# Will this change to a Trainium2 kernel pass its check?

The kernel runs 3 model parts in a row (internlm, longf, tinymoe) on the 8 cores of one Trainium2 chip. It is written with Tile and Bass and kept as a source tree under src/, which a build step joins into one file. The check builds it, runs it in the instruction-level simulator with the race detector on, and compares the outputs with a reference. The source before the change passes.

## The change

~~~diff
--- a/src/internlm/config.py
+++ b/src/internlm/config.py
@@ -13,12 +13,7 @@
 CHUNKS = 2
 ANGLE_PARTS = (range(1), range(1, TILES))
 READ = 768
-NEAR_COLUMNS = READ // 8
 FAR_COLUMNS = (WIDTH - READ) // 8
-BOTH = FAR_COLUMNS + NEAR_COLUMNS
-PACK = TILES * FAR_COLUMNS + NEAR_COLUMNS
 OWN = (TILES - 1) * ROWS
-BANK_OWNERS = 3
-def spot(i):
-    return slice(BOTH + (i - 1) * FAR_COLUMNS, BOTH + i * FAR_COLUMNS) if i else slice(0, BOTH)
+SPOT = 32
 
--- a/src/internlm/loads.py
+++ b/src/internlm/loads.py
@@ -1,7 +1,7 @@
 import concourse.bass as bass
 from src.common.stream import Load
 from src.common.types import P
-from src.internlm.config import ANGLE_PARTS, CHUNKS, READ, ROWS, STEPS, TILES, WEIGHTS
+from src.internlm.config import ANGLE_PARTS, CHUNKS, FAR_COLUMNS, QUERIES, READ, ROWS, STEPS, TILES, WEIGHTS
 def projection_loads(k, plan, c, weights):
     size = STEPS // CHUNKS
     for w in weights:
@@ -25,8 +25,13 @@
     yield from angle_loads(k, plan, 1)
     yield from x[3:]
 def output_loads(k, plan, core):
-    yield Load(plan.w_o, plan.w_o[:], k.ins["internlm_w_o"][:, :].rearrange("(g p) n -> p g n", p=P))
-    for i in range(1, TILES):
-        mine = plan.x_rows[(i - 1) * ROWS : i * ROWS, :]
+    w = k.ins["internlm_w_o"]
+    heads = w[bass.ds(core * (QUERIES * P), QUERIES * P), 0:READ].rearrange("(g p) n -> p g n", p=P)
+    yield Load(plan.w_near, plan.w_near[:], heads)
+    for i in range(TILES):
+        mine = plan.x_rows[i * ROWS : (i + 1) * ROWS, :]
         yield Load(plan.x_rows, mine, k.ins["internlm_x"][bass.ds(core * ROWS + i * P, ROWS), 0:READ])
+def far_loads(k, plan, core):
+    src = k.ins["internlm_w_o"][:, bass.ds(core * FAR_COLUMNS + READ, FAR_COLUMNS)].rearrange("(r g p) n -> p r g n", g=QUERIES, p=P)
+    yield Load(plan.w_far, plan.w_far[:], src, "gpsimd")
 
--- a/src/internlm/output.py
+++ b/src/internlm/output.py
@@ -1,64 +1,55 @@
 from src.common import rows
 from src.common.evac import copy
 from src.common.first import on_first
-from src.common.norms import add_parts
 from src.common.pe import chain
-from src.common.types import ALU, CORES, ENGINE, F32, P
-from src.internlm.config import BANK_OWNERS, BOTH, FAR_COLUMNS, NEAR_COLUMNS, OWN, QUERIES, READ, ROWS, TILES, spot
+from src.common.types import CORES, ENGINE, F32, P
+from src.internlm.config import FAR_COLUMNS, OWN, QUERIES, READ, ROWS, SPOT, TILES
 HALVES = rows.columns(0, READ, READ // 2)
-FAR, FIRST = slice(0, FAR_COLUMNS), slice(FAR_COLUMNS, BOTH)
-def share(k, banks, plan, i, columns):
-    bank = banks.take("share", [P, columns.stop - columns.start], F32)
-    chain(k.nc, bank[:], [(plan.mixed[i][:, g, :], plan.w_o[:, g, columns]) for g in range(QUERIES)])
-    return bank[:]
 def near_part(k, link, plan, i, engines=("act", "dve")):
     part = plan.near_part.take()
     for columns, engine in zip(HALVES, engines):
-        copy(k.nc, engine, part[:, columns], share(k, k.parts, plan, i, columns))
+        bank = (k.parts if i else k.far).take("share", [P, READ // 2], F32)
+        chain(k.nc, bank[:], [(plan.mixed[i][:, g, :], plan.w_near[:, g, columns]) for g in range(QUERIES)])
+        copy(k.nc, engine, part[:, columns], bank[:])
     rows.scatter(link, plan.near_parts[i][:], part[:])
+def own_rows(plan, i):
+    return plan.y_rows[(i - 1) * SPOT : (i - 1) * SPOT + ROWS, :] if i else plan.y_first[:]
+def sum_rows(k, plan, i):
+    out, spot = own_rows(plan, i), slice((i - 1) * SPOT, (i - 1) * SPOT + ROWS) if i else slice(0, ROWS)
+    mine = k.consts.ident[: OWN + ROWS, i * ROWS : (i + 1) * ROWS]
+    for columns, engine in zip(HALVES, ("act", "dve")):
+        bank = k.flips.take("sums", [P, READ // 2], F32)[spot, :]
+        chain(k.nc, bank, [(mine, plan.x_rows[:, columns]), (k.consts.owners(), plan.near_parts[i][:, columns])])
+        copy(k.nc, engine, out[:, columns], bank)
 def near_sum(k, link, plan, i):
-    mine = k.consts.ident[:OWN, (i - 1) * ROWS : i * ROWS]
-    for columns, engine in zip(HALVES, ("act", "dve")):
-        bank = k.flips.take("sums", [ROWS, READ // 2], F32)
-        pairs = [(mine, plan.x_rows[:, columns]), (k.consts.owners(), plan.near_parts[i][:, columns])]
-        chain(k.nc, bank[:], pairs)
-        copy(k.nc, engine, plan.y_rows[i][:, columns], bank[:])
-    rows.gather(link, plan.y_near[i][:], plan.y_rows[i][:])
-def by_owners(columns, width, count):
-    for first in range(0, CORES, count):
-        owners = slice(first, min(first + count, CORES))
-        yield owners, slice(columns + owners.start * width, columns + owners.stop * width)
-def far_part(k, link, plan, i, engines=("act", "dve")):
-    part, n = plan.far_part.take(), 0
-    part = part[:] if i == 0 else part[:, :, FAR]
-    for width, first, count, mine in ((FAR_COLUMNS, READ, BANK_OWNERS, FAR), (NEAR_COLUMNS, 0, CORES // 2, FIRST))[: 2 if i == 0 else 1]:
-        for owners, columns in by_owners(first, width, count):
-            bank = share(k, k.parts if i == 1 else k.far, plan, i, columns)
-            copy(k.nc, engines[n % len(engines)], part[:, owners, mine], bank.rearrange("t (s c) -> t s c", c=width))
-            n += 1
-    link.scatter(plan.far_parts[i][:], part, "R t S c -> S t R c")
-def far_sum(k, plan, i):
-    out = plan.y_far[:, spot(i)]
-    add_parts(k.nc, out, plan.far_parts[i][:])
-    k.nc.vector.tensor_tensor(out, out, plan.x_far[:, spot(i)], ALU.add)
+    sum_rows(k, plan, i)
+    rows.gather(link, plan.y_near[i][:], own_rows(plan, i))
+def gather_heads(link, plan, i):
+    link.gather(plan.mix_all[i][:], plan.mixed[i][:], "R e g t -> S e R g t")
+def own_far(plan, i):
+    return plan.y_far[:, i * FAR_COLUMNS : (i + 1) * FAR_COLUMNS]
+def project_far(k, plan, i):
+    out = k.far.take("far", [P, FAR_COLUMNS], F32)
+    heads = [(plan.mix_all[i][:, r, g, :], plan.w_far[:, r, g, :]) for r in range(CORES) for g in range(QUERIES)]
+    chain(k.nc, out[:], [(k.consts.ident[:], own_far(plan, i)), *heads])
+    copy(k.nc, "act", own_far(plan, i), out[:])
 def send_far(link, plan):
-    plan.landed = link.to_first([plan.far[:, :, :]], [(lambda rank: plan.far[rank, :, :], plan.y_far[:])])
+    pairs = [(lambda rank: plan.far[rank, :, :], plan.y_far[:]), (lambda rank: plan.first[rank, :, :], plan.y_first[:])]
+    plan.landed = link.to_first([plan.far[:, :, :], plan.first[:, :, :]], pairs)
 def store_near(k, plan, tiles):
     def store():
         for i in tiles:
             k.nc.sync.dma_start(out=k.outs[0][i * P : (i + 1) * P, 0:READ], in_=plan.y_near[i][:])
     on_first(k.tc, store)
 def store_far(k, link, plan):
-    out, far = k.outs[0], plan.far[1:, :, :].rearrange("r p c -> p r c")
-    def others(rows, first, width):
-        return rows[:, first + width : first + CORES * width].rearrange("t (r c) -> t r c", c=width)
+    out, far, queue = k.outs[0], plan.far[1:, :, :].rearrange("r p c -> p r c"), k.nc.sync
     def store():
-        queue = k.nc.sync
+        own = plan.y_far[:].rearrange("p (i c) -> p i c", i=TILES)
+        queue.dma_start(out=out[:, READ : READ + FAR_COLUMNS].rearrange("(i p) c -> p i c", p=P), in_=own)
+        queue.dma_start(out=out[0:ROWS, 0:READ], in_=plan.y_first[:])
+        queue.dma_start(out=out[ROWS:P, 0:READ].rearrange("(r t) c -> r t c", t=ROWS), in_=plan.first[1:, :, :])
         for i in range(TILES):
-            tile = out[i * P : (i + 1) * P, :]
-            at = spot(i).start
-            for first, width, at in ((READ, FAR_COLUMNS, at), (0, NEAR_COLUMNS, at + FAR_COLUMNS))[: 1 if i else 2]:
-                queue.dma_start(out=tile[:, first : first + width], in_=plan.y_far[:, at : at + width])
-                queue.dma_start(out=others(tile, first, width), in_=far[:, :, at : at + width])
+            others = out[i * P : (i + 1) * P, READ + FAR_COLUMNS :].rearrange("t (r c) -> t r c", c=FAR_COLUMNS)
+            queue.dma_start(out=others, in_=far[:, :, i * FAR_COLUMNS : (i + 1) * FAR_COLUMNS])
     link.collect([plan.landed], store, ENGINE.SP)
 
--- a/src/internlm/plan.py
+++ b/src/internlm/plan.py
@@ -3,12 +3,10 @@
 from src.common.types import BF16, CORES, F32, P
 from src.internlm.config import (
     ANGLE_PARTS,
-    BOTH,
     CHUNKS,
     FAR_COLUMNS,
     HEAD,
     OWN,
-    PACK,
     QUERIES,
     READ,
     ROWS,
@@ -29,24 +27,26 @@
                 name, width = WEIGHTS[w]
                 self.w[c][w] = s.take(name, [P, STEPS // CHUNKS, width], BF16, "load-attn2")
         self.xT = Ring(a, "xT", [P, STEPS, P], BF16, A, 2, "attn1")
-        s = k.area(GATHERED, D + 36_864)
-        self.near_parts = {i: s.take("near_parts", [P, READ], BF16, "load-attn2") for i in tiles if i}
-        self.far_parts = [s.take("far_parts", [P, CORES, FAR_COLUMNS if i else BOTH], BF16, "load-crit2") for i in tiles]
-        self.w_o = s.take("w_o", [P, QUERIES, WIDTH], BF16, "load-crit2")
+        self.mix_all = [a.sbuf("mix_all", [P, CORES, QUERIES, P], BF16, GATHERED + 4096 * i, "load-crit2") for i in tiles]
+        s = k.area(D + 28_672, D + 36_864)
+        self.w_far = s.take("w_far", [P, CORES, QUERIES, FAR_COLUMNS], BF16, "load-crit2")
+        self.w_near = s.take("w_near", [P, QUERIES, READ], BF16, "load-crit2")
         s = k.area(Y_ALL, Y_ALL + 20_480)
         self.y_near = {i: s.take("y_near", [P, READ], BF16, "load-attn2") for i in tiles if i}
-        self.y_rows = {i: s.take("y_rows", [ROWS, READ], BF16, "attn1-ffn2") for i in tiles if i}
-        self.x_rows = s.take("x_rows", [OWN, READ], BF16, "load-attn2")
-        self.x_far = s.take("x_far", [P, PACK], BF16, "load-moe")
-        self.y_far = s.take("y_far", [P, PACK], BF16, "crit2-moe")
-        self.far = k.nc.dram_tensor("far", [CORES, P, PACK], BF16)
+        self.near_parts = {i: s.take("near_parts", [P, READ], BF16, "load-attn2") for i in tiles if i}
+        self.near_part = s.ring("near_part", [P, READ], BF16, 2, "attn1-attn2")
+        self.x_rows = s.take("x_rows", [OWN + ROWS, READ], BF16, "load-moe")
+        self.y_rows = s.take("y_rows", [P, READ], BF16, "attn1-ffn2")
+        self.y_far = s.take("y_far", [P, TILES * FAR_COLUMNS], BF16, "load-moe")
+        self.far = k.nc.dram_tensor("far", [CORES, P, TILES * FAR_COLUMNS], BF16)
+        self.first = k.nc.dram_tensor("first", [CORES, ROWS, READ], BF16)
+        self.near_parts[0] = a.sbuf("first_parts", [P, READ], BF16, GATHERED + 16_384, "moe")
+        self.y_first = a.sbuf("y_first", [ROWS, READ], BF16, GATHERED + 17_920, "moe")
         self.first_xT = a.sbuf("first_xT", [P, STEPS, P], BF16, A + 8192, "attn1-attn2")
-        self.near_part = s.ring("near_part", [P, READ], BF16, 2, "attn1-attn2")
         self.junk = Ring(a, "junk", [P, WIDTH], BF16, A + 24_576, 1, "load-attn1")
         self.xg = Ring(a, "xg", [P, WIDTH], BF16, A + 28_672, 2, "load-attn1")
         self.gain = a.sbuf("gain", [P, WIDTH], BF16, B + 25_600, "load-attn1")
         self.gain_row = a.sbuf("gain_row", [1, WIDTH], BF16, B + 29_696, "load")
-        self.far_part = Ring(a, "far_part", [P, CORES, BOTH], BF16, B + 25_600, 2, "proj1-attn2")
         s = k.area(WORK, WORK_END)
         self.angles = [
             [s.take(name, [P, len(part), HEAD // 2], BF16, "load-attn1") for name in ("cos", "sin")] for part in ANGLE_PARTS
--- a/src/internlm/tokens.py
+++ b/src/internlm/tokens.py
@@ -3,7 +3,7 @@
 from src.common.norms import inverse_root, mean_square
 from src.common.pe import flip
 from src.common.types import ALU, BF16, F32, P
-from src.internlm.config import EPS, FAR_COLUMNS, NEAR_COLUMNS, READ, STEPS, WIDTH, spot
+from src.internlm.config import EPS, FAR_COLUMNS, READ, STEPS, WIDTH
 HALF = STEPS // 2
 def spread_gain(k, plan):
     size = WIDTH // 4
@@ -25,10 +25,8 @@
     roots(k, plan, i, core)
 def roots(k, plan, i, core):
     inverse_root(k.nc, plan.root[:, i : i + 1], plan.mean_square[:, i : i + 1], EPS, k.consts.half[:])
-    mine = plan.x_far[:, spot(i)]
-    k.nc.gpsimd.tensor_copy(mine[:, :FAR_COLUMNS], plan.x[i][:, bass.ds(core * FAR_COLUMNS + READ, FAR_COLUMNS)])
-    if i == 0:
-        k.nc.gpsimd.tensor_copy(mine[:, FAR_COLUMNS:], plan.x[i][:, bass.ds(core * NEAR_COLUMNS, NEAR_COLUMNS)])
+    mine = plan.y_far[:, i * FAR_COLUMNS : (i + 1) * FAR_COLUMNS]
+    k.nc.gpsimd.tensor_copy(mine, plan.x[i][:, bass.ds(core * FAR_COLUMNS + READ, FAR_COLUMNS)])
 def flip_tokens(k, plan, i):
     xT = plan.flipped[i] = plan.xT.take() if i else plan.first_xT
     blocks = plan.scaled[i][:].rearrange("t (p s) -> t s p", s=STEPS)
--- a/src/longf/loads.py
+++ b/src/longf/loads.py
@@ -1,6 +1,7 @@
 import concourse.bass as bass
 from src.common.stream import Load
 from src.common.types import P
+from src.internlm.output import own_rows
 from src.longf.config import FIRST_TILE, HALF, HEAD, HEADS, NORMS, OWN, ROW_DOWN, ROW_NORMS, ROW_O, ROW_QKV, ROWS_A_TILE, TILES, WORKERS
 HEAD_COLUMNS = HEADS * HEAD
 def by_step(src):
@@ -27,6 +28,6 @@
     for j in range(TILES):
         for h in range(2):
             at = h * OWN + j * ROWS_A_TILE
-            rows = before.y_rows[FIRST_TILE + j][:, h * HALF : (h + 1) * HALF]
+            rows = own_rows(before, FIRST_TILE + j)[:, h * HALF : (h + 1) * HALF]
             k.nc.sync.dma_start(out=plan.x_own[at : at + ROWS_A_TILE, :], in_=rows)
 
--- a/src/longf/plan.py
+++ b/src/longf/plan.py
@@ -60,11 +60,10 @@
         self.y = s.take("y2", [P, HALF], BF16, "ffn2-out")
         s = k.area(WEIGHTS2 + 4608, WEIGHTS2 + 13_824)
         self.part = [s.take("part2", [P, CORES, STEPS // 2, OWN], BF16, "moe") for _ in range(2)]
-        s = k.area(GATHERED, GATHERED + 6144)
+        s = k.area(GATHERED + 4096, GATHERED + 16_384)
         self.midT_all = s.take("mid2T_all", [P, CORES, STEPS, OWN], BF16, "ffn2")
-        s = k.area(D + 34_816, D + 36_864)
+        self.parts = [s.take("parts2", [P, CORES, STEPS // 2 * OWN], BF16, "ffn2") for _ in range(2)]
+        s = k.area(GATHERED + 19_456, GATHERED + 20_480)
         self.x_own = s.take("x2_own", [P, HALF], BF16, "ffn2")
         self.eighth = s.take("b_down_eighth", [P, STEPS], F32, "ffn2")
-        s = k.area(D + 28_672, D + 36_864)
-        self.parts = [s.take("parts2", [P, CORES, STEPS // 2 * OWN], BF16, "ffn2") for _ in range(2)]
 
--- a/src/main.py
+++ b/src/main.py
@@ -5,7 +5,7 @@
     columns = ("internlm_w_q", "internlm_w_k", "internlm_w_v", "longf_w_up", "tinymoe_gates")
     experts = ("tinymoe_w_gate", "tinymoe_w_up", "tinymoe_w_down")
     spec = {name: (None, EIGHT) for name in columns} | {name: (EIGHT, None, None) for name in experts}
-    return spec | {"internlm_w_o": (EIGHT, None), "longf_b_up": (EIGHT,), "longf_w_down": (EIGHT, None)}
+    return spec | {"longf_b_up": (EIGHT,), "longf_w_down": (EIGHT, None)}
 def tile_stack_internlm_longf_tinymoe_kernel(tc, ins, outs):
     with ExitStack() as stack:
         run(tc, ins, outs, stack)
--- a/src/schedule.py
+++ b/src/schedule.py
@@ -9,6 +9,7 @@
 from src.internlm import output as output1
 from src.internlm import qkv as qkv1
 from src.internlm import tokens as tokens1
+from src.internlm.config import TILES as TILES1
 from src.internlm.plan import Plan as Plan1
 from src.longf import attention as attention2
 from src.longf import loads as loads2
@@ -23,7 +24,7 @@
 from src.tinymoe import tokens as tokens3
 from src.tinymoe.pipeline import Pipeline
 from src.tinymoe.plan import Plan as Plan3
-LATER_SENDS = 8
+LATER_SENDS = 9
 class Schedule:
     def __init__(self, k):
         self.k = k
@@ -44,7 +45,8 @@
         self.load(loads1.first_loads(self.k, self.one))
         self.core, self.pool_core = self.k.nc.sync.partition_id(), self.k.nc.gpsimd.partition_id()
         one, two = self.one, self.two
-        arrivals = (*one.near_parts.values(), *one.y_near.values(), *one.far_parts, two.near_mix_all, two.near_parts, two.near_out_rows)
+        near = [t for i in range(1, TILES1) for t in (one.near_parts[i], one.y_near[i])]
+        arrivals = (*near, *one.mix_all, two.near_mix_all, two.near_parts, two.near_out_rows)
         self.connect([t[:] for t in arrivals], len(arrivals), spare=LATER_SENDS)
     def internlm(self):
         k, p = self.k, self.one
@@ -58,6 +60,7 @@
             qkv1.project(k, p, i, c, (0,), (i, c) == (0, 0), c == 1)
         return {
             "load_w_o": lambda: self.load(loads1.output_loads(k, p, self.core)),
+            "load_far": lambda: self.load(loads1.far_loads(k, p, self.pool_core)),
             "stats": lambda i: tokens1.statistics(k, p, i, self.pool_core),
             "square": lambda i, half: tokens1.square_half(k, p, i, half),
             "add_squares": lambda i: tokens1.add_squares(k, p, i, self.pool_core),
@@ -83,8 +86,9 @@
             "mix": lambda i: attention1.mix_values(k, p, i),
             "near_part": lambda i, *engines: output1.near_part(k, self.link, p, i, engines or ("act", "dve")),
             "near_sum": lambda i: output1.near_sum(k, self.link, p, i),
-            "far_part": lambda i, *engines: output1.far_part(k, self.link, p, i, engines or ("act", "dve")),
-            "far_sum": lambda i: output1.far_sum(k, p, i),
+            "heads": lambda i: output1.gather_heads(self.link, p, i),
+            "far_out": lambda i: output1.project_far(k, p, i),
+            "first_sum": lambda: output1.sum_rows(k, p, 0),
             "send_far": lambda: output1.send_far(self.link, p),
             "store_near": lambda *tiles: output1.store_near(k, p, tiles),
             "store_far": lambda: output1.store_far(k, self.link, p),
@@ -92,9 +96,10 @@
     def longf(self):
         k, p = self.k, self.two
         def own_links():
-            self.connect([t[:] for t in (p.mix_all, p.midT_all, *p.parts)], 4, "own")
+            self.connect([t[:] for t in (p.mix_all, p.midT_all, *p.parts, self.one.near_parts[0])], 5, "own")
         def last_links():
-            self.connect([p.midT_all[:], self.three.parts[:], self.three.y_all[:], self.one.far[:, :, :]], 4, "last")
+            arrivals = (p.midT_all[:], self.three.parts[:], self.three.y_all[:], self.one.far[:, :, :], self.one.first[:, :, :])
+            self.connect(arrivals, 4, "last")
         group = attention2.near_group()
         tile = attention2.tile_group
         near_steps = (
--- a/src/score.py
+++ b/src/score.py
@@ -31,8 +31,10 @@
 mix = step("mix")
 near_part = step("near_part")
 near_sum = step("near_sum")
-far_part = step("far_part")
-far_sum = step("far_sum")
+heads = step("heads")
+far_out = step("far_out")
+first_sum = step("first_sum")
+load_far = step("load_far")
 send_far = step("send_far")
 store_near = step("store_near")
 store_far = step("store_far")
@@ -75,34 +77,36 @@
 load_lower = step("load_lower")
 INTERNLM = (
     spread_gain(), wake(20), scale(0), flip(0), stats(0), load_w_o(), load_biases(), load_rows(), load_lift(1, 0),
-    kv(0, 0), scale(1), flip(1), stats(1), kv(0, 1), raise_key(), turn_key(), scale(2), load_heads(),
+    kv(0, 0), scale(1), flip(1), stats(1), kv(0, 1), raise_key(), turn_key(), scale(2), load_heads(), load_far(),
     kv(1, 0), kv(1, 1), flip_key(), flip(2), stats(2), q(1, 0), q(1, 1), scale(3), raise_heads(1), turn(1), kv(2, 0),
     flip(3), stats(3), kv(2, 1), flip_heads(1), q(2, 0), score(1), begin_weights(1), q(2, 1), raise_heads(2), end_weights(1), turn(2),
     kv(3, 0), late_consts(), kv(3, 1), flip_weights(1), scale(4), q(3, 0), flip_heads(2), mix(1), q(3, 1), raise_heads(3),
-    score(2), begin_weights(2), turn(3), near_part(1, "act", "act"), square(4, 0), flip(4), flip_heads(3), end_weights(2), score(3), near_consts(),
-    flip_weights(2, "act", "act"), begin_weights(3), kv(4, 0), mix(2), kv(4, 1), end_weights(3), flip_weights(3), near_part(2), square(4, 1), add_squares(4), mix(3), q(4, 0),
-    near_part(3), q(4, 1), raise_heads(4), turn(4),
+    score(2), begin_weights(2), turn(3), near_part(1, "act", "act"), square(4, 0), flip(4), flip_heads(3), end_weights(2), score(3),
+    near_consts(), flip_weights(2, "act", "act"), begin_weights(3), kv(4, 0), mix(2), kv(4, 1), end_weights(3), flip_weights(3), near_part(2),
+    square(4, 1), add_squares(4), mix(3), q(4, 0), near_part(3), q(4, 1), raise_heads(4), turn(4),
 )
 CROSSING = (
-    near_sum(1), wake(8), near_sum(2), wake(8), near_sum(3), mark_sent(1), load_lift(1, 1, after=1), load_lift(0, 1),
+    near_sum(1), q(0, 0), near_sum(2), q(0, 1), raise_query(), near_sum(3), heads(1), heads(2), mark_sent(1), load_lift(1, 1, after=1),
+    load_lift(0, 1),
     flip_heads(4), score(4), flip2(0), begin_weights(4), project2(0), flip2(1), flip_heads2(0), project2(1), flip_heads2(1), flip2(2),
     project2(2), flip_heads2(2),
 )
 LONGF = (
-    near_attend(0), near_attend(1), end_weights(4), near(0), flip_weights(4), near_attend(2), mix(4), near_attend(3), mark_sent(2),
+    near_attend(0), near_attend(1), near(0), wake(10), near_attend(2), near_attend(3), heads(3), mark_sent(2),
     load_lift(0, 0, after=2), load_lower(0), load_small(),
-    near_part(4), q(0, 0), q(0, 1), flip_rows(), raise_query(), turn_query(), weigh2(0),
-    near(1), flip_query(), near(2), far_part(1, "act"), near(3), near(4), wake(4), near(5), near(6), near_sum(4),
-    weigh2(1), score(0), wake(8),
-    near(7), mark_sent(3), load_lift(2, 1, after=3), load_lift(2, 0), begin_weights(0), far_part(2), end_weights(0), flip2(3), project2(3),
-    flip_weights(0), flip_heads2(3), mix(0), far_part(3), widen_gain(),
+    end_weights(4), flip_weights(4), flip_rows(), mix(4), wake(8),
+    near(1), near_part(4, "act", "act"), far_out(1), near(2), near(3), near(4), wake(4), near(5), near(6), heads(4),
+    near_sum(4), turn_query(), flip_query(), weigh2(0), wake(8),
+    near(7), mark_sent(3), load_lift(2, 1, after=3), load_lift(2, 0), far_out(2), flip2(3), project2(3), weigh2(1), flip_heads2(3),
+    score(0), far_out(3), widen_gain(),
 )
 TINYMOE = (
-    flip3(), flip_weights2(0), mix2(0), weigh2(2), flip_weights2(1), lift(0, 0), mix2(1), lift(0, 1), far_part(4), far_part(0), load_own(), links(0),
-    flip_weights2(2), weigh2(3), mix2(2), lift(0, 2), lift(0, 3), flip_weights2(3), mix2(3), own(0), load_lower(1), load_lift(3),
-    load_lower(2), lift(1, 0), scales(), far_sum(1), lift(1, 1), lift(1, 2), factors(), gate(0), lift(1, 3), gate(1), far_sum(2),
-    spread_norm(0), spread_norm(1), lower(0), far_sum(3), lift(2, 0), lift(2, 1), own(1), lift(2, 2), lift(2, 3), own(2), mark_sent(6),
-    load_lift(4, after=6), load_lower(3), load_lower(4), far_sum(4), gate(2), lower(1), far_sum(0), expert(3), own_lift(0), own_lift(1), own_lift(2),
+    flip3(), flip_weights2(0), mix2(0), begin_weights(0), weigh2(2), flip_weights2(1), lift(0, 0), mix2(1), end_weights(0), lift(0, 1),
+    flip_weights2(2), weigh2(3), mix2(2), lift(0, 2), flip_weights(0), lift(0, 3), flip_weights2(3), mix(0), heads(0), mix2(3), far_out(4),
+    load_own(), links(0), own(0), load_lower(1), load_lift(3),
+    load_lower(2), lift(1, 0), scales(), near_part(0), lift(1, 1), far_out(0), lift(1, 2), factors(), gate(0), lift(1, 3), gate(1),
+    spread_norm(0), spread_norm(1), first_sum(), lower(0), lift(2, 0), lift(2, 1), own(1), lift(2, 2), lift(2, 3), own(2), mark_sent(6),
+    load_lift(4, after=6), load_lower(3), load_lower(4), gate(2), lower(1), expert(3), own_lift(0), own_lift(1), own_lift(2),
     own_lower(0), own_lower(1), own_lower(2), own(3), own_lower(3), own_lower(4), own_lower(5), own(4), links(1), send_far(),
     store_near(1, 2, 3, 4), expert(4), own(5), store_far(), lower(4), finish(0), own(6), own(7), finish(1), finish(2),
 )
--- a/src/tinymoe/plan.py
+++ b/src/tinymoe/plan.py
@@ -19,9 +19,9 @@
             self.up.append(a.sbuf("up", [P, STEPS, HIDDEN], BF16, lift + MATRIX, lift_life))
             self.down.append(a.sbuf("down", [P, HIDDEN_STEPS, WIDTH], BF16, lower, lower_life))
         s = k.area(WORK + 2048, WORK_END - 3296)
+        self.hT = s.take("hT", [P, STEPS, TOKENS], BF16, "moe-moe2")
         self.gated = s.ring("gated", [P, HIDDEN_STEPS, TOKENS], F32, 2, "moe-moe2")
         self.lifted = s.ring("lifted", [P, HIDDEN_STEPS, TOKENS], F32, 2, "moe-moe2")
-        self.hT = s.take("hT", [P, STEPS, TOKENS], BF16, "moe-moe2")
         self.root = s.take("root3", [P, TOKENS], F32, "moe-moe2")
         self.factor = s.take("factor", [P, EXPERTS, TOKENS], F32, "moe-moe2")
         source = SOURCE_WIDTH // P
@@ -37,7 +37,7 @@
         self.gain_raw = s.take("gain3", [P, STEPS // 2, 2], BF16, "attn2-moe2")
         self.gain = s.take("gain3_wide", [P, STEPS // 2, 2], F32, "attn2-moe2")
         self.gates = s.take("gates", [TOKENS, EXPERTS], BF16, "attn2-moe2")
-        s = k.area(GATHERED + 6144, GATHERED + 20_480)
+        s = k.area(D + 28_672, D + 36_864)
         self.parts = s.take("parts3", [TOKENS, CORES, COLUMNS], BF16, "ffn2-out")
         self.y_all = s.take("y3_all", [TOKENS, CORES, COLUMNS], BF16, "ffn2-out")
         self.total = s.take("total3", [TOKENS, COLUMNS], BF16, "ffn2-out")
~~~

## Review

The change moves tiles in the regions GATHERED, D, Y_ALL and WORK and adds one send to the own link and one arrival to the last. Which files exist in src/, and where could the regions and links be defined?

~~~text
$ wc -l src/*
    1 src/NAME
  206 src/build.py
   64 src/common/arena.py
   40 src/common/consts.py
   11 src/common/evac.py
   25 src/common/exchange.py
   30 src/common/first.py
   11 src/common/memory.py
   41 src/common/norms.py
   11 src/common/order.py
   15 src/common/pe.py
   29 src/common/program.py
    7 src/common/rows.py
   15 src/common/softmax.py
   23 src/common/stream.py
   11 src/common/types.py
   41 src/internlm/attention.py
   23 src/internlm/config.py
   31 src/internlm/loads.py
   63 src/internlm/output.py
   70 src/internlm/plan.py
   44 src/internlm/qkv.py
   38 src/internlm/tokens.py
   63 src/longf/attention.py
   23 src/longf/config.py
   31 src/longf/loads.py
   72 src/longf/near.py
   71 src/longf/own.py
   19 src/longf/params.py
   69 src/longf/plan.py
   14 src/longf/qkv.py
   11 src/longf/tokens.py
   11 src/main.py
  198 src/schedule.py
  108 src/score.py
   10 src/tinymoe/config.py
   41 src/tinymoe/experts.py
   18 src/tinymoe/loads.py
   16 src/tinymoe/output.py
   37 src/tinymoe/pipeline.py
   44 src/tinymoe/plan.py
   38 src/tinymoe/tokens.py
 1744 total
~~~

The listing shows src/common/arena.py, likely holding placement, and src/internlm/plan.py the tiles. How does the arena decide which tiles share bytes, and what does it check when lives follow each other?

~~~text
$ cat -n src/common/arena.py | sed -n '1,64p'
1	from math import prod
2	from src.common.types import BYTES
3	SLOT = 36_864
4	A, B, C, D = (n * SLOT for n in range(4))
5	SMALL = 4 * SLOT
6	END = 212_800
7	BANK = 2048
8	PHASES = ("load", "attn1", "proj1", "attn2", "crit2", "ffn2", "moe", "moe2", "out")
9	def size_of(shape, dtype):
10	    return -(-prod(shape[1:]) * BYTES[dtype] // 32) * 32
11	class Arena:
12	    def __init__(self, tc, stack):
13	        self.pool = stack.enter_context(tc.sbuf_pool(name="arena", bufs=1))
14	        self.banks = stack.enter_context(tc.psum_pool(name="banks", bufs=1))
15	        self.spots = []
16	        self.count = 0
17	    def fresh(self, name):
18	        self.count += 1
19	        return f"{name}_{self.count}"
20	    def claim(self, name, at, size, life):
21	        first, last = (PHASES.index(x) for x in (life.split("-") * 2)[:2])
22	        assert at % 32 == 0 and at + size <= END, (name, at, size)
23	        for other, lo, hi, since, until in self.spots:
24	            clash = at < hi and lo < at + size and first <= until and since <= last
25	            assert not clash, f"{name} and {other} share bytes"
26	        self.spots.append((name, at, at + size, first, last))
27	    def put(self, name, shape, dtype, at):
28	        label = self.fresh(name)
29	        return self.pool.tile(list(shape), dtype, name=label, tag=label, offset=at)
30	    def sbuf(self, name, shape, dtype, at, life):
31	        self.claim(name, at, size_of(shape, dtype), life)
32	        return self.put(name, shape, dtype, at)
33	    def psum(self, name, shape, dtype, bank):
34	        assert bank + -(-prod(shape[1:]) * BYTES[dtype] // BANK) <= 8, name
35	        label = self.fresh(name)
36	        return self.banks.tile(list(shape), dtype, name=label, tag=label, offset=bank * BANK)
37	class Area:
38	    def __init__(self, arena, start, end):
39	        self.arena, self.at, self.end = arena, start, end
40	    def _room(self, name, shape, dtype, count=1):
41	        at = self.at
42	        self.at += size_of(shape, dtype) * count
43	        assert self.at <= self.end, f"{name} ends at {self.at}, past {self.end}"
44	        return at
45	    def take(self, name, shape, dtype, life):
46	        return self.arena.sbuf(name, shape, dtype, self._room(name, shape, dtype), life)
47	    def ring(self, name, shape, dtype, count, life):
48	        return Ring(self.arena, name, shape, dtype, self._room(name, shape, dtype, count), count, life)
49	class Banks:
50	    def __init__(self, arena, banks, width=1):
51	        self.arena, self.places, self.turn = arena, banks[::width], 0
52	    def take(self, name, shape, dtype):
53	        bank = self.places[self.turn % len(self.places)]
54	        self.turn += 1
55	        return self.arena.psum(name, shape, dtype, bank)
56	class Ring:
57	    def __init__(self, arena, name, shape, dtype, at, count, life):
58	        self.arena, self.name, self.shape, self.dtype, self.at, self.count, self.turn = arena, name, list(shape), dtype, at, count, 0
59	        self.size = size_of(shape, dtype)
60	        arena.claim(name, at, self.size * count, life)
61	    def take(self):
62	        at = self.at + self.size * (self.turn % self.count)
63	        self.turn += 1
64	        return self.arena.put(self.name, self.shape, self.dtype, at)
~~~

The listing names src/internlm/plan.py with 70 lines, the file that the change alters most in placement. At which offsets and with which lives do the tiles of the first layer lie before the change?

~~~text
$ cat -n src/internlm/plan.py | sed -n '1,70p'
1	from src.common.arena import A, B, C, D, Ring
2	from src.common.memory import GATHERED, WORK, WORK_END, X_OWN, Y_ALL
3	from src.common.types import BF16, CORES, F32, P
4	from src.internlm.config import (
5	    ANGLE_PARTS,
6	    BOTH,
7	    CHUNKS,
8	    FAR_COLUMNS,
9	    HEAD,
10	    OWN,
11	    PACK,
12	    QUERIES,
13	    READ,
14	    ROWS,
15	    STEPS,
16	    TILES,
17	    TURNED,
18	    WEIGHTS,
19	    WIDTH,
20	)
21	class Plan:
22	    def __init__(self, k):
23	        a = k.arena
24	        tiles = range(TILES)
25	        self.x = [a.sbuf("x", [P, WIDTH], BF16, C + 4096 * i, "load-attn2" if i == TILES - 1 else "load-attn1") for i in tiles]
26	        s, self.w = k.area(C + 20_480, C + 36_864), [[None] * len(WEIGHTS) for _ in range(CHUNKS)]
27	        for w in (1, 2, 0):
28	            for c in range(CHUNKS):
29	                name, width = WEIGHTS[w]
30	                self.w[c][w] = s.take(name, [P, STEPS // CHUNKS, width], BF16, "load-attn2")
31	        self.xT = Ring(a, "xT", [P, STEPS, P], BF16, A, 2, "attn1")
32	        s = k.area(GATHERED, D + 36_864)
33	        self.near_parts = {i: s.take("near_parts", [P, READ], BF16, "load-attn2") for i in tiles if i}
34	        self.far_parts = [s.take("far_parts", [P, CORES, FAR_COLUMNS if i else BOTH], BF16, "load-crit2") for i in tiles]
35	        self.w_o = s.take("w_o", [P, QUERIES, WIDTH], BF16, "load-crit2")
36	        s = k.area(Y_ALL, Y_ALL + 20_480)
37	        self.y_near = {i: s.take("y_near", [P, READ], BF16, "load-attn2") for i in tiles if i}
38	        self.y_rows = {i: s.take("y_rows", [ROWS, READ], BF16, "attn1-ffn2") for i in tiles if i}
39	        self.x_rows = s.take("x_rows", [OWN, READ], BF16, "load-attn2")
40	        self.x_far = s.take("x_far", [P, PACK], BF16, "load-moe")
41	        self.y_far = s.take("y_far", [P, PACK], BF16, "crit2-moe")
42	        self.far = k.nc.dram_tensor("far", [CORES, P, PACK], BF16)
43	        self.first_xT = a.sbuf("first_xT", [P, STEPS, P], BF16, A + 8192, "attn1-attn2")
44	        self.near_part = s.ring("near_part", [P, READ], BF16, 2, "attn1-attn2")
45	        self.junk = Ring(a, "junk", [P, WIDTH], BF16, A + 24_576, 1, "load-attn1")
46	        self.xg = Ring(a, "xg", [P, WIDTH], BF16, A + 28_672, 2, "load-attn1")
47	        self.gain = a.sbuf("gain", [P, WIDTH], BF16, B + 25_600, "load-attn1")
48	        self.gain_row = a.sbuf("gain_row", [1, WIDTH], BF16, B + 29_696, "load")
49	        self.far_part = Ring(a, "far_part", [P, CORES, BOTH], BF16, B + 25_600, 2, "proj1-attn2")
50	        s = k.area(WORK, WORK_END)
51	        self.angles = [
52	            [s.take(name, [P, len(part), HEAD // 2], BF16, "load-attn1") for name in ("cos", "sin")] for part in ANGLE_PARTS
53	        ]
54	        self.root = s.take("root", [P, TILES], F32, "load-attn1")
55	        self.mean_square = s.take("mean_square", [P, TILES], F32, "load-attn1")
56	        self.squares = s.take("squares", [P, 2], F32, "load-attn1")
57	        self.raw = s.ring("raw", [P, TURNED, HEAD], BF16, 1, "attn1")
58	        self.qk = s.ring("qk", [P, TURNED, HEAD], BF16, 1, "attn1")
59	        self.part = s.ring("part", [P, 2, TURNED, HEAD], BF16, 1, "attn1")
60	        self.qkT = s.take("qkT", [P, TILES, TURNED, P], BF16, "attn1")
61	        self.v = s.take("v", [P, TILES, HEAD], BF16, "attn1")
62	        self.weights = s.ring("weights", [P, TILES, P], BF16, 2, "attn1")
63	        self.weightsT = s.ring("weightsT", [P, TILES, QUERIES, P], BF16, 1, "attn1")
64	        self.small = s.ring("small", [P, 4, QUERIES], F32, 4, "attn1")
65	        self.mix = k.area(X_OWN, Y_ALL).ring("mix", [P, QUERIES, P], BF16, TILES, "attn1-attn2")
66	        self.scaled, self.flipped, self.projected, self.raws, self.heads = {}, {}, {}, {}, {}
67	        self.scores, self.scored, self.weighted, self.mixed = {}, {}, {}, {}
68	    def angles_of(self, i):
69	        part = next(n for n, tiles in enumerate(ANGLE_PARTS) if i in tiles)
70	        return [t[:, i - ANGLE_PARTS[part][0], :] for t in self.angles[part]]
~~~

The plan shows weights, weightsT and small in WORK with life attn1 and mix at X_OWN with life attn1-attn2. For tiles on shared bytes the arena compares declared lives, not the order of steps. The schedule calls self.connect with counts and spare, which likely ends in src/common/exchange.py. How are gather, scatter, to_first and collect built and what do they signal?

~~~text
$ cat -n src/common/exchange.py | sed -n '1,25p'
1	from contextlib import contextmanager
2	from src.common import first
3	from src.common.types import CHIP
4	class Exchange:
5	    def __init__(self, tc, handle, spare):
6	        self.tc, self.handle, self.used = tc, handle, spare
7	    def _send(self, out, src, **pattern):
8	        sem = self.handle.sems[self.used]
9	        self.used += 1
10	        got = self.handle.remote_dma_broadcast_einops(out, src, remote_sem=sem, **pattern)
11	        self.handle.wait_inc(sem, got, acquire=[out])
12	    def to_first(self, wholes, pairs):
13	        sem = self.handle.sems[self.used]
14	        self.used += 1
15	        return sem, first.send(self.tc, self.handle, sem, pairs), wholes
16	    def collect(self, received, store, *queues):
17	        first.collect(self.tc, self.handle, received, store, *queues)
18	    def gather(self, out, src, pattern, **sizes):
19	        self._send(out, src, repeat=pattern, sizes=sizes)
20	    def scatter(self, out, src, pattern, **sizes):
21	        self._send(out, src, rearrange=pattern, sizes=sizes)
22	@contextmanager
23	def exchange(tc, outs, sends, stream=None, spare=0):
24	    with tc.collective(replica_groups=CHIP, shared_outs=outs, sems=sends + spare, stream=stream) as handle:
25	        yield Exchange(tc, handle, spare)
~~~

The plan imports GATHERED, WORK, X_OWN and Y_ALL from src/common/memory.py. At which numbers do these regions set their limits?

~~~text
$ grep -rnE . src/common/memory.py
1:from src.common.arena import C, D, END
2:from src.common.program import CONSTANTS_END
3:WEIGHTS2 = CONSTANTS_END
4:X_OWN = WEIGHTS2 + 23_040
5:Y_ALL = X_OWN + 2560
6:BIASES = Y_ALL + 5 * 4096
7:WORK = BIASES + 1792
8:WORK_END = END
9:EARLY = C
10:LATE = C + 12_288
11:GATHERED = D + 8192
~~~

memory.py puts GATHERED at D + 8192, and exchange.py takes semaphores from index spare upwards. The first link needs 16 arrivals plus 9. The exchange file showed one wait_inc per gather or scatter with the arrival as its acquired tile. Which expert slots and WORK tiles does the third layer place, with which lives?

~~~text
$ cat -n src/tinymoe/plan.py | sed -n '1,44p'
1	from src.common.arena import A, B, C, D
2	from src.common.memory import GATHERED, WORK, WORK_END
3	from src.common.types import BF16, CORES, F32, P
4	from src.tinymoe.config import COLUMNS, EXPERTS, HIDDEN, HIDDEN_STEPS, SOURCE_WIDTH, STEPS, TOKENS, WIDTH
5	MATRIX = 12_288
6	PLACES = (
7	    (A, "crit2-moe", A + 2 * MATRIX, "attn2-moe"),
8	    (B, "load-moe", B + 2 * MATRIX, "crit2-moe"),
9	    (C + MATRIX, "ffn2-moe", C, "moe"),
10	    (A, "moe2", A + 2 * MATRIX, "moe2"),
11	    (B, "moe2", B + 2 * MATRIX, "moe2"),
12	)
13	class Plan:
14	    def __init__(self, k):
15	        a = k.arena
16	        self.gate, self.up, self.down = [], [], []
17	        for lift, lift_life, lower, lower_life in PLACES:
18	            self.gate.append(a.sbuf("gate", [P, STEPS, HIDDEN], BF16, lift, lift_life))
19	            self.up.append(a.sbuf("up", [P, STEPS, HIDDEN], BF16, lift + MATRIX, lift_life))
20	            self.down.append(a.sbuf("down", [P, HIDDEN_STEPS, WIDTH], BF16, lower, lower_life))
21	        s = k.area(WORK + 2048, WORK_END - 3296)
22	        self.gated = s.ring("gated", [P, HIDDEN_STEPS, TOKENS], F32, 2, "moe-moe2")
23	        self.lifted = s.ring("lifted", [P, HIDDEN_STEPS, TOKENS], F32, 2, "moe-moe2")
24	        self.hT = s.take("hT", [P, STEPS, TOKENS], BF16, "moe-moe2")
25	        self.root = s.take("root3", [P, TOKENS], F32, "moe-moe2")
26	        self.factor = s.take("factor", [P, EXPERTS, TOKENS], F32, "moe-moe2")
27	        source = SOURCE_WIDTH // P
28	        d = k.area(D + 3520, GATHERED)
29	        self.scale = d.take("scale3", [TOKENS, 1], F32, "moe")
30	        self.high = d.take("high", [TOKENS, 1], BF16, "moe")
31	        self.low = d.take("low", [TOKENS, 1], F32, "moe")
32	        self.scales = d.take("scales", [TOKENS, 2, TOKENS], BF16, "moe")
33	        self.yT = d.take("yT", [P, source, TOKENS], BF16, "moe-moe2")
34	        self.squares = d.take("squares", [P, source, TOKENS], BF16, "moe")
35	        self.hidden = k.area(D, D + 1536).ring("hidden3", [P, HIDDEN_STEPS, TOKENS], BF16, 2, "moe-moe2")
36	        s = k.area(WORK_END - 128, WORK_END)
37	        self.gain_raw = s.take("gain3", [P, STEPS // 2, 2], BF16, "attn2-moe2")
38	        self.gain = s.take("gain3_wide", [P, STEPS // 2, 2], F32, "attn2-moe2")
39	        self.gates = s.take("gates", [TOKENS, EXPERTS], BF16, "attn2-moe2")
40	        s = k.area(GATHERED + 6144, GATHERED + 20_480)
41	        self.parts = s.take("parts3", [TOKENS, CORES, COLUMNS], BF16, "ffn2-out")
42	        self.y_all = s.take("y3_all", [TOKENS, CORES, COLUMNS], BF16, "ffn2-out")
43	        self.total = s.take("total3", [TOKENS, COLUMNS], BF16, "ffn2-out")
44	        self.part = a.sbuf("part3", [TOKENS, WIDTH], BF16, C, "moe2-out")
~~~

The change takes banks k.parts, k.far and k.flips by name. Where are the PSUM bank sets defined?

~~~text
$ grep -rnE . src/common/program.py
1:from src.common.arena import END, SMALL, Area, Arena, Banks
2:from src.common.consts import Consts
3:from src.common.order import Marks
4:from src.common.stream import Stream
5:CONSTANTS_END = SMALL + 1376
6:class Program:
7:    def __init__(self, tc, ins, outs, stack):
8:        self.tc, self.nc, self.ins, self.outs = tc, tc.nc, ins, outs
9:        self.arena = Arena(tc, stack)
10:        self.consts = Consts(self.nc, Area(self.arena, SMALL, CONSTANTS_END))
11:        self.marks = Marks(tc)
12:        self.stream = Stream(tc, self.marks)
13:        self.flips = Banks(self.arena, [0, 1])
14:        self.spread = Banks(self.arena, [2, 3, 4, 5])
15:        self.pairs = Banks(self.arena, [2, 3])
16:        self.wide = Banks(self.arena, [2, 3, 4, 5], width=2)
17:        self.turns = Banks(self.arena, [5, 4])
18:        self.mixes = Banks(self.arena, [5])
19:        self.heads = Banks(self.arena, [7, 6])
20:        self.parts = Banks(self.arena, [4, 5])
21:        self.far = Banks(self.arena, [6, 7])
22:        self.near = Banks(self.arena, [2, 3])
23:        self.scores = Banks(self.arena, [4, 5, 0, 1, 0, 1, 0, 1, 0, 1])
24:        self.sums = Banks(self.arena, [6, 7])
25:        self.lifts = Banks(self.arena, [2, 3, 4, 5])
26:        self.lone = Banks(self.arena, [0])
27:        self.own = Banks(self.arena, [0, 4, 5])
28:    def area(self, start=CONSTANTS_END, end=END):
29:        return Area(self.arena, start, end)
~~~

The change delays mix(0). Which banks and which tiles do the first layer's attention steps take?

~~~text
$ cat -n src/internlm/attention.py | sed -n '1,41p'
1	from src.common.evac import copy
2	from src.common.pe import chain, flip
3	from src.common.softmax import exponents, normalize
4	from src.common.types import BF16, F32, P
5	from src.internlm.config import HEAD, QUERIES, SCALE, TILES
6	BANK_TILES = 4
7	def score(k, plan, i, g):
8	    ring = (k.pairs if i else k.parts) if i < BANK_TILES else k.wide
9	    out = ring.take("score", [P, i + 1, P], F32)
10	    query, keys = plan.qkT[:, i, g, :], plan.qkT[:, :, QUERIES, :]
11	    for first in range(0, i + 1, BANK_TILES):
12	        last = min(first + BANK_TILES, i + 1)
13	        k.nc.tensor.matmul(out[:, first:last, :], lhsT=query, rhs=keys[:, first:last, :], start=True, stop=last <= i)
14	    chain(k.nc, out[:, i, :], [(k.consts.ident[:], k.consts.upto[:])], start=False)
15	    return out
16	def score_heads(k, plan, i):
17	    plan.scores[i] = [score(k, plan, i, g)[:].rearrange("t j r -> t (j r)") for g in range(QUERIES)]
18	def begin_weights(k, plan, i):
19	    tiles = plan.weighted[i] = [plan.weights.take() for _ in range(QUERIES)]
20	    flat = [t[:].rearrange("t j r -> t (j r)")[:, : (i + 1) * P] for t in tiles]
21	    plan.scored[i] = flat, plan.small.take()[:]
22	    exponents(k.nc, flat, plan.scores[i], SCALE, plan.scored[i][1])
23	def end_weights(k, plan, i):
24	    normalize(k.nc, *plan.scored[i])
25	def weigh(k, plan, i):
26	    score_heads(k, plan, i)
27	    begin_weights(k, plan, i)
28	    end_weights(k, plan, i)
29	def flip_weights(k, plan, i, engines=("dve", "act")):
30	    count = i + 1
31	    turned = plan.weightsT.take()
32	    for g, engine in enumerate(engines):
33	        bank = (k.flips if count == TILES else k.turns).take("turn", [P, count, P], BF16)
34	        flip(k.nc, bank, [plan.weighted[i][g][:, j, :] for j in range(count)], k.consts.ident)
35	        copy(k.nc, engine, turned[:, :count, g, :], bank[:])
36	    plan.weighted[i] = turned
37	def mix_values(k, plan, i):
38	    out = (k.sums if i == TILES - 1 else k.mixes).take("mix", [HEAD, QUERIES, P], F32)
39	    chain(k.nc, out[:], [(plan.v[:, j, :], plan.weighted[i][:, j]) for j in range(i + 1)])
40	    plan.mixed[i] = plan.mix.take()
41	    copy(k.nc, "act", plan.mixed[i][:], out[:])
~~~

attention.py puts score(0) into k.parts, banks 4 and 5, until begin_weights(0), now behind flip3, flip_weights2(0) and mix2(0). Which banks and which tiles do the second layer's attention steps take?

~~~text
$ cat -n src/longf/attention.py | sed -n '1,63p'
1	from dataclasses import dataclass
2	from src.common.evac import copy
3	from src.common.pe import chain, flip
4	from src.common.softmax import softmax
5	from src.common.types import BF16, CORES, F32, P
6	from src.longf.config import HEAD, HEADS, NEAR, NEAR_TILES, SCALE, TILES
7	@dataclass(frozen=True)
8	class Group:
9	    queries: slice
10	    count: int
11	    keys: range
12	def near_group():
13	    return Group(slice(1, 2 * NEAR, 2), NEAR, range(NEAR_TILES))
14	def tile_group(j):
15	    return Group(slice(j * P, (j + 1) * P), P, range(max(0, j - 1), min(TILES, j + 2)))
16	def masks(k, plan, group):
17	    if group.count == NEAR:
18	        return [(0, plan.near_mask)]
19	    own = group.queries.start // P
20	    return [(n * P, k.consts.since if key < own else k.consts.upto) for n, key in enumerate(group.keys) if key != own]
21	def score(k, plan, group, h):
22	    width = len(group.keys) * P
23	    out = k.scores.take("score2", [group.count, width], F32)
24	    mine = slice(h * HEAD, (h + 1) * HEAD)
25	    keys = plan.qkT[mine, 1, group.keys[0] * P : (group.keys[-1] + 1) * P]
26	    k.nc.tensor.matmul(out[:], lhsT=plan.qkT[mine, 0, group.queries], rhs=keys, start=True, stop=False)
27	    adds = masks(k, plan, group)
28	    for last, (at, mask) in enumerate(adds, 1):
29	        pair = (k.consts.ident[: group.count, : group.count], mask[:])
30	        chain(k.nc, out[:, at : at + mask.shape[-1]], [pair], start=False, stop=last == len(adds))
31	    return out
32	def score_heads(k, plan, group):
33	    plan.scored[group] = [score(k, plan, group, h)[:] for h in range(HEADS)]
34	def soften(k, plan, group):
35	    tiles = plan.weighted[group] = [plan.weights.take() for _ in range(HEADS)]
36	    flat = [t[: group.count].rearrange("t j r -> t (j r)")[:, : len(group.keys) * P] for t in tiles]
37	    softmax(k.nc, flat, plan.scored[group], SCALE, plan.small.take()[: group.count])
38	def weigh(k, plan, group):
39	    score_heads(k, plan, group)
40	    soften(k, plan, group)
41	def flip_weights(k, plan, group):
42	    turned = []
43	    for h, engine in enumerate(("dve", "act")):
44	        bank = k.flips.take("flip", [P, len(group.keys), group.count], BF16)
45	        weights = plan.weighted[group][h]
46	        flip(k.nc, bank, [weights[: group.count, n, :] for n in range(len(group.keys))], k.consts.ident)
47	        turned.append(plan.weightsT.take())
48	        copy(k.nc, engine, turned[h][:, : len(group.keys), : group.count], bank[:])
49	    plan.weighted[group] = turned
50	def mix_values(k, plan, group, out):
51	    sums = k.sums.take("mix2", [P, group.count], F32)
52	    for h in range(HEADS):
53	        at = 2 * HEADS * HEAD + h * HEAD
54	        turned = plan.weighted[group][h]
55	        pairs = [(plan.qkv[:, key, at : at + HEAD], turned[:, n, : group.count]) for n, key in enumerate(group.keys)]
56	        chain(k.nc, sums[h * HEAD : (h + 1) * HEAD, :], pairs)
57	    copy(k.nc, "act", out, sums[:] if group.count == NEAR else sums[:].rearrange("e (s t) -> e s t", s=CORES))
58	def owned(plan, j):
59	    return plan.mix[:].rearrange("e (s j t) -> e s j t", s=CORES, j=TILES)[:, :, j, :]
60	def gather_near(link, plan):
61	    link.gather(plan.near_mix_all[:], plan.near_mix[:], "R e t -> S e R t")
62	def scatter_own(link, plan):
63	    link.scatter(plan.mix_all[:], plan.mix[:], "R e (S t) -> S e R t")
~~~

The scores ring takes 4, 5 for the near group and 0, 1 for later tiles, so score(0) in banks 4 and 5 stays intact there. The plans show hT, gated, lifted, root3 and factor from WORK + 2048 on, over tiles of the first layer. Which lines of src/tinymoe write them, and into which banks?

~~~text
$ grep -rnE 'take\(|plan\.(hT|root|factor|gated|lifted|yT|squares)|^def |^[A-Z_, ]+ = |k\.(flips|own|lone|lifts|far|parts|sums|near|pairs)' src/tinymoe
src/tinymoe/tokens.py:7:SOURCE_STEPS = SOURCE_WIDTH // P
src/tinymoe/tokens.py:8:def flip_tokens(k, plan, before):
src/tinymoe/tokens.py:10:        bank, mine = k.flips.take("flip", [P, SOURCE_STEPS // 2, TOKENS], BF16), range(b, SOURCE_STEPS, 2)
src/tinymoe/tokens.py:14:            scale_and_shift(k.nc, engine, plan.yT[:, n, :], bank[:, n // 2, :], gain, bias)
src/tinymoe/tokens.py:17:        scaled(k.nc, engine, plan.hT[:, n, :], plan.yT[:, n % SOURCE_STEPS, :], plan.gain[:, n // 2, n % 2 : n % 2 + 1])
src/tinymoe/tokens.py:18:def scales(k, plan):
src/tinymoe/tokens.py:20:    nc.scalar.activation(plan.squares[:], plan.yT[:], FN.Square)
src/tinymoe/tokens.py:21:    total = k.sums.take("squares", [TOKENS, 1], F32)
src/tinymoe/tokens.py:22:    chain(nc, total[:], [(plan.squares[:, n, :], k.consts.one[:]) for n in range(SOURCE_STEPS)])
src/tinymoe/tokens.py:29:def factors(k, plan):
src/tinymoe/tokens.py:32:    root = k.sums.take("root", [P, TOKENS], F32)
src/tinymoe/tokens.py:34:    nc.vector.tensor_copy(plan.root[:], root[:])
src/tinymoe/tokens.py:35:    factor = k.sums.take("factor", [P, EXPERTS, TOKENS], F32)
src/tinymoe/tokens.py:38:    nc.vector.tensor_copy(plan.factor[:], factor[:])
src/tinymoe/experts.py:4:def lift_banks(k, count=2):
src/tinymoe/experts.py:5:    return [k.lifts.take("lift", [P, HIDDEN_STEPS, TOKENS], F32) for _ in range(count)]
src/tinymoe/experts.py:6:def lift_matrix(k, plan, w, bank, steps):
src/tinymoe/experts.py:8:        last = chain(k.nc, bank[:, f, :], [(w[:, s, f * P : (f + 1) * P], plan.hT[:, s, :]) for s in range(STEPS)])
src/tinymoe/experts.py:10:def lift(k, plan, x, quarter, sums):
src/tinymoe/experts.py:15:def gate(k, plan, x, sums):
src/tinymoe/experts.py:17:    gated, lifted, hidden = plan.gated.take(), plan.lifted.take(), plan.hidden.take()
src/tinymoe/experts.py:19:    nc.vector.tensor_tensor(gated[:], sums[0][:], plan.root[:].unsqueeze(1).to_broadcast(wide), ALU.mult)
src/tinymoe/experts.py:21:    nc.vector.tensor_tensor(lifted[:], sums[1][:], plan.factor[:, x, :].unsqueeze(1).to_broadcast(wide), ALU.mult)
src/tinymoe/experts.py:24:def lower(k, plan, x, hidden, sums):
src/tinymoe/experts.py:34:def residual(k, plan, c, bank):
src/tinymoe/experts.py:39:            k.nc.tensor.matmul(out, lhsT=plan.yT[:, 2 * s + b, :], rhs=k.consts.eighth[:], start=False, stop=False, skip_group_check=True)
src/tinymoe/experts.py:40:def output_banks(k):
src/tinymoe/config.py:1:TOKENS = 96
src/tinymoe/config.py:2:WIDTH = 1536
src/tinymoe/config.py:3:SOURCE_WIDTH = 768
src/tinymoe/config.py:4:EXPERTS = 5
src/tinymoe/config.py:5:HIDDEN = 512
src/tinymoe/config.py:6:STEPS = WIDTH // 128
src/tinymoe/config.py:7:HIDDEN_STEPS = HIDDEN // 128
src/tinymoe/config.py:8:COLUMNS = WIDTH // 8
src/tinymoe/config.py:9:BANK_COLUMNS = 512
src/tinymoe/config.py:10:EPS = 1e-6
src/tinymoe/output.py:5:def partial(k, plan, sums):
src/tinymoe/output.py:8:def scatter(link, plan):
src/tinymoe/output.py:10:def finish(k, link, plan):
(68 lines in all)
~~~

Each new send by gather or scatter ends in remote_dma_broadcast_einops and wait_inc; to_first goes through first.send. Where in the library are collective and wait_inc defined?

~~~text
$ grep -rnE 'def (collective|wait_inc|remote_dma_broadcast_einops|remote_dma|release|acquire)|shared_outs|class .*Collective' lib/concourse
(library or docs, not printed)
~~~

The grep pointed to tile.py line 603 for TileCollectiveContext, line 727 for wait_inc and line 952: does remote_dma_broadcast_einops restrict a source that starts at partition 32, 64 or 96?

~~~text
$ cat -n lib/concourse/tile.py | sed -n '952,1031p'
(library or docs, not printed)
~~~

Lines 952 to 1009 of tile.py show no check on the source's first partition in that wrapper; the layer below was not read, so that point stays open. The release of the links' semaphores and the entry barrier's code were not read. Does the changed kernel pass the check?

## Verdict

1. The change replaces far partial sums by gathered heads, moves tile 0 through near_parts[0], and delays mix(0).
2. Bytes: mix_all ends at GATHERED + 20480, where w_far starts; w_far 5120 plus w_near 3072 fill 8192. midT_all 6144 plus two parts2 of 3072 fill GATHERED + 4096 to 16384. near_parts[0], y_first and x_own lie over mix_all[4], which far_out(4) reads before load_own and links(0) in the score. Remote arrivals there likely rest on the entry barrier, which tile.py 972-974 names; its code was not read.
3. WORK: hT is 2304 bytes from WORK + 2048, ending below qkT at 4448, so flip3 spares v and weights until mix(0). gate(0) follows mix(0).
4. Banks: score(0) holds 4 and 5. Until begin_weights(0), far_out(3) uses 6 or 7, flip3 and flip_weights2 use 0 and 1, mix2 uses 6 or 7. lift(0) holds 2 and 3.
5. Semaphores: the first link has 16 sends, own five, last four; spare nine fits five plus four. The release order was not read.
6. The remote source at partitions 32, 64 and 96 is open, likely harmless. Heaviest risk: item 2; likely ordered. Result: passes.

Forecast: passes.

## The check

~~~text
tile_stack_internlm_longf_tinymoe.py: 40 modules, 1577 lines
Relative error of output 0 in the simulator: 3.739e-03
Relative error of output 1 in the simulator: 7.063e-03
Relative error of output 2 in the simulator: 8.037e-03
1 passed
~~~

## What the pass rests on

The check passed with errors of 3.739e-03, 7.063e-03 and 8.037e-03. Safety likely rests on hT lying first at WORK + 2048, clear of v and weights while mix(0) follows flip3. How do the documentation pages say Tile treats pool tiles placed by offset on shared bytes?

~~~text
$ grep -rnE 'offset=|\boffset\b.*(tile|pool)|overlap.*(tile|pool)|(tile|pool).*overlap|share(s|d)? bytes' docs/trainium-docs/programming-models/02-tile.md
(library or docs, not printed)
~~~

In which lines of src/tinymoe/tokens.py and experts.py, with which engines, is hT written by flip_tokens and read by lift?

~~~text
$ grep -rnE 'quarter|engine|hT|for (s|n|f|b) in|flip\(' src/tinymoe
src/tinymoe/tokens.py:9:    for b, engine in enumerate(("act", "dve")):
src/tinymoe/tokens.py:11:        flip(k.nc, bank, [before.near_out_rows[:, pair_columns(n)] for n in mine], k.consts.ident)
src/tinymoe/tokens.py:12:        for n in mine:
src/tinymoe/tokens.py:14:            scale_and_shift(k.nc, engine, plan.yT[:, n, :], bank[:, n // 2, :], gain, bias)
src/tinymoe/tokens.py:15:    for n in range(STEPS):
src/tinymoe/tokens.py:16:        engine = "act" if n % 4 == 3 else "dve"
src/tinymoe/tokens.py:17:        scaled(k.nc, engine, plan.hT[:, n, :], plan.yT[:, n % SOURCE_STEPS, :], plan.gain[:, n // 2, n % 2 : n % 2 + 1])
src/tinymoe/tokens.py:22:    chain(nc, total[:], [(plan.squares[:, n, :], k.consts.one[:]) for n in range(SOURCE_STEPS)])
src/tinymoe/tokens.py:31:    both = [plan.scales[:, n, :] for n in range(2)]
src/tinymoe/experts.py:7:    for f in steps:
src/tinymoe/experts.py:8:        last = chain(k.nc, bank[:, f, :], [(w[:, s, f * P : (f + 1) * P], plan.hT[:, s, :]) for s in range(STEPS)])
src/tinymoe/experts.py:10:def lift(k, plan, x, quarter, sums):
src/tinymoe/experts.py:11:    which, half = divmod(quarter, 2)
src/tinymoe/experts.py:29:        for f in range(HIDDEN_STEPS):
src/tinymoe/experts.py:37:        for b in range(2):
src/tinymoe/plan.py:22:        self.hT = s.take("hT", [P, STEPS, TOKENS], BF16, "moe-moe2")
src/tinymoe/loads.py:13:    for name, tile in [(("gate", plan.gate[x]), ("up", plan.up[x]))[n] for n in which]:
src/tinymoe/pipeline.py:19:            (self.lowered, 1): [plan.down[x - 1], before, *sums, plan.hT],
~~~

The grep pointed to 02-tile.md lines 48 to 71: SBUF and PSUM tiles placed with offset= are allowed to overlap, and a first write waits for the last use of tiles written earlier on its bytes. Does the text say what happens when that last use comes later in the program than the first write?

~~~text
$ cat -n docs/trainium-docs/programming-models/02-tile.md | sed -n '46,72p'
(library or docs, not printed)
~~~

Lines 48 to 63 of 02-tile.md show that a first write waits for the last use of tiles written earlier on its bytes, and that the compile stops with a deadlock where a single instruction has its input tile and its output tile on shared bytes. Does the old place of hT, behind gated and lifted, now stop the build?

hT lies first at WORK + 2048, so its 2304 bytes end at WORK + 4352, below qkT, v and weights. Behind gated and lifted, 3072 bytes each, it covers WORK + 8192 to 10496, over v at 8288 to 9568. flip3 writes hT, mostly on dve, before mix(0) reads v. That first write waits for the last use of v, but lift(0, 0) on the tensor engine needs hT ahead of mix(0). The build should stop with a deadlock.

~~~diff
--- a/src/tinymoe/plan.py
+++ b/src/tinymoe/plan.py
@@ -19,9 +19,9 @@
             self.up.append(a.sbuf("up", [P, STEPS, HIDDEN], BF16, lift + MATRIX, lift_life))
             self.down.append(a.sbuf("down", [P, HIDDEN_STEPS, WIDTH], BF16, lower, lower_life))
         s = k.area(WORK + 2048, WORK_END - 3296)
-        self.hT = s.take("hT", [P, STEPS, TOKENS], BF16, "moe-moe2")
         self.gated = s.ring("gated", [P, HIDDEN_STEPS, TOKENS], F32, 2, "moe-moe2")
         self.lifted = s.ring("lifted", [P, HIDDEN_STEPS, TOKENS], F32, 2, "moe-moe2")
+        self.hT = s.take("hT", [P, STEPS, TOKENS], BF16, "moe-moe2")
         self.root = s.take("root3", [P, TOKENS], F32, "moe-moe2")
         self.factor = s.take("factor", [P, EXPERTS, TOKENS], F32, "moe-moe2")
         source = SOURCE_WIDTH // P
~~~

Likely a deadlock at the build: Tile's scheduler should be unable to start the first write of hT in flip3, in src/tinymoe/tokens.py line 17, because v on the same bytes is still read by mix(0), which stands behind lift(0, 0).

~~~text
tile_stack_internlm_longf_tinymoe.py: 40 modules, 1577 lines
E   concourse.bass_interp.DeadlockException: Deadlock detected!
E   Tile x2_own_85_195 (needed by I-1854, InstDMACopy from src/longf/loads.py:32) is waiting for a slot of tag 'x2_own_85' (without tag= or offset=, a tile's tag is its name) of pool 'arena' (bufs=1); live tiles on the bytes of that tag's free slots: mix_all_23_133.
E   Tile hT_102_212 (needed by I-1587, InstTensorScalarPtr from src/common/evac.py:11) is waiting for a slot of tag 'hT_102' (without tag= or offset=, a tile's tag is its name) of pool 'arena' (bufs=1); live tiles on the bytes of that tag's free slots: v_50_160.
E   If tiles on the same bytes must be live at the same time, give one of them other bytes, for example with offset= or a larger ring window.
Core 0 deadlocked waiting for tile slot x2_own_85_195 (space=SB, bytes=98304, tag=Some("x2_own_85_arena_97")) in I-1854
Core 0 deadlocked waiting for tile slot hT_102_212 (space=SB, bytes=294912, tag=Some("hT_102_arena_97")) in I-1587
Core 0 deadlocked waiting for tile slot hT_102_212 (space=SB, bytes=294912, tag=Some("hT_102_arena_97")) in I-1590
(cores stuck: [0]; every core's waits and its program are in check.log)
1 failed
~~~

## Why

In src/tinymoe/plan.py the change places hT first at WORK + 2048, where its 2304 bytes end at WORK + 4352, clear of v. This matters because the changed src/score.py puts flip3, which writes hT, ahead of mix(0), which reads v; before the change mix(0) came first. With only the hT line moved back behind gated and lifted, Tile's scheduler stopped the build: a write of hT waited for a slot on whose bytes v was live. The runs isolate neither what kept mix(0) back nor why x2_own waited on mix_all, and do not separately test the links' semaphores, entry barrier or remote sources. On v's bytes, hT held while mix(0) preceded flip3 and failed once flip3 came first; on bytes clear of v, it held in that order.

Read before the verdict: src/common/arena.py:1-64, src/internlm/plan.py:1-70, src/common/exchange.py:1-25, src/tinymoe/plan.py:1-44, src/internlm/attention.py:1-41, src/longf/attention.py:1-63, lib/concourse/tile.py:952-1031.
